# Will this change to a Trainium2 kernel pass its check?

The kernel runs 3 model parts in a row (sdxl, openelm, qwen317) on the 8 cores of one Trainium2 chip. It is written with Tile and Bass and kept as a source tree under src/, which a build step joins into one file. The check builds it, runs it in the instruction-level simulator with the race detector on, and compares the outputs with a reference. The source before the change passes.

## The change

~~~diff
--- a/src/openelm/hand_over.py
+++ b/src/openelm/hand_over.py
@@ -1,4 +1,3 @@
-from src.common.kernel import Act
 from src.common.order import section
 from src.common.outputs import to_rank_zero
 from src.openelm import qkv
--- a/src/qwen317/ffn.py
+++ b/src/qwen317/ffn.py
@@ -1,7 +1,7 @@
 from src.common.arena import BF16
 from src.common.banks import Banks
 from src.common.consts import vec
-from src.common.exchange import ALL, all_gather, send
+from src.common.exchange import all_gather, send
 from src.common.kernel import Act, Alu
 from src.common.matmul import accumulate, gated
 from src.common.order import section
--- a/src/sdxl/ln1.py
+++ b/src/sdxl/ln1.py
@@ -3,24 +3,17 @@
 from src.common.kernel import Act, Alu
 from src.common.warm import warm
 from src.sdxl.config import EPS
-def stats_dve(s, x, st, bn):
+def stats(s, x, st, bn):
     dve = s.dve
     for i in range(4):
         n = dve.did(dve.eng.bn_stats(out=bn[:, i, :], in_=x[:, 320 * i:320 * i + 320]))
     dve.wait(dve, n)
     return dve.did(dve.eng.bn_aggr(out=st[:, 0:2], in_=bn))
-def stats_act(s, x, st, junk):
-    act = s.act
-    act.wait(act, act.did(act.eng.activation(junk[:, :], x[:, :], Act.Copy, accum_out=st[:, 2:3])))
-    act.wait(act, act.did(act.eng.activation(st[:, 0:1], st[:, 2:3], Act.Copy, scale=-1.0 / 1280)))
-    return act.did(act.eng.activation(junk[:, :], x[:, :], Act.Square, bias=st[:, 0:1], accum_out=st[:, 1:2]))
-def normalize(s, x, xn, st, by_act, n):
-    act, dve = s.act, s.dve
-    r = st[:, 3:4]
-    act.wait(act if by_act else dve, n)
-    act.wait(act, act.did(act.eng.activation(r, st[:, 1:2], Act.Ln, scale=1.0 / 1280 if by_act else 1.0, bias=s.k.eps[EPS])))
-    dve.wait(act, act.did(act.eng.activation(r, r, Act.Exp, scale=-0.5)))
-    return dve.did(dve.eng.tensor_scalar(out=xn[:, :], in0=x[:, :], scalar1=st[:, 0:1], scalar2=r, op0=Alu.add if by_act else Alu.subtract, op1=Alu.mult))
+def rstd(s, st, n):
+    act, r = s.act, st[:, 2:3]
+    act.wait(s.dve, n)
+    act.wait(act, act.did(act.eng.activation(r, st[:, 1:2], Act.Ln, bias=s.k.eps[EPS])))
+    return act.did(act.eng.activation(r, r, Act.Exp, scale=-0.5))
 def turn(s, normed):
     k, t, pe, act, dve = s.k, s.k.t, s.pe, s.act, s.dve
     banks = t.banks("ln1", "turned")
@@ -43,14 +36,17 @@
             ready[kk] = dve, dve.did(dve.eng.tensor_scalar(out=out, in0=src, scalar1=g, scalar2=b, op0=Alu.mult, op1=Alu.add))
     return {kk: ready[kk] for kk in (4, 0, 5, 6, 1, 7, 2, 8, 3, 9)}
 def run(s):
-    t, st = s.k.t, s.k.t["st1"]
+    t, st, dve = s.k.t, s.k.t["st1"], s.dve
     s.act.eng.preload_act_table_set("natural_log_exp_and_others")
     copy = turn_vectors(s, 0, t.bank("ln1", "vectors"))
     warm(s, 10, "ln1")
-    a = stats_dve(s, t["x0"], st[:, 0:4], st[:, 16:40].rearrange("p (a b) -> p a b", b=6))
-    b = stats_act(s, t["x1"], st[:, 4:8], t["junk"])
-    normed = [normalize(s, t["x0"], t["xn0"], st[:, 0:4], False, a)]
-    s.dve.wait(s.dve, copy())
-    normed.append(normalize(s, t["x1"], t["xn1"], st[:, 4:8], True, b))
+    found = [rstd(s, st[:, 4 * j:4 * j + 4], stats(s, t[f"x{j}"], st[:, 4 * j:4 * j + 4], st[:, 8 + 24 * j:32 + 24 * j].rearrange("p (a b) -> p a b", b=6)))
+             for j in range(2)]
+    normed = []
+    for j in range(2):
+        dve.wait(s.act, found[j])
+        normed.append(dve.did(dve.eng.tensor_scalar(out=t[f"xn{j}"][:, :], in0=t[f"x{j}"][:, :], scalar1=st[:, 4 * j:4 * j + 1],
+                                                    scalar2=st[:, 4 * j + 2:4 * j + 3], op0=Alu.subtract, op1=Alu.mult)))
+    dve.wait(dve, copy())
     return turn(s, normed)
 
--- a/src/sdxl/plan.py
+++ b/src/sdxl/plan.py
@@ -38,7 +38,6 @@
     ("y0R", 166912, [128, 8, 640], BF16, "s_ffn", "e_ffn"),
     *((f"x{j}", 156672 + 2560 * j, [128, 1280], BF16, "setup", "s_self") for j in range(2)),
     *((f"xn{j}", 161792 + 2560 * j, [128, 1280], BF16, "s_self", "s_self") for j in range(2)),
-    ("junk", 146432, [128, 1280], BF16, "s_self", "s_self"),
     ("st1", 132608, [128, 64], F32, "s_self", "s_self"),
     ("st2", 132864, [128, 30], F32, "s_self", "s_self"),
     ("hT", 177152, [128, 10, 256], BF16, "s_self", "s_self"),
--- a/src/sdxl/qkv.py
+++ b/src/sdxl/qkv.py
@@ -30,7 +30,7 @@
             cols = slice(128 * i, 128 * i + m)
             project("q", i, m, HALF, lambda kk: t["s_wq"][:, kk, cols], hT, (dve, act)[i % 2], t["qT"][0:m, i, :], SCALE)
         s.finished(s.pe, "s_wq", "s_wk", "s_wv", "hT", "xn0", "xn1", "ident", "vstage0")
-        s.finished(act, "qT", "hT", "junk", "st1", "vecs0", "epsc", "x1", *k.pair)
+        s.finished(act, "qT", "hT", "st1", "vecs0", "epsc", *k.pair)
         s.finished(dve, "qT", "hT", "st1", "vecs0", "x0", "x1", "xn0", "xn1", *k.pair)
 def exchange(k):
     t = k.t
~~~

## Review

The diff moves both layer-norm statistics of src/sdxl/ln1.py to one engine and drops the tile junk. This look is to find out what src/sdxl/ln1.py does before the change: which engine reads and writes st1, x0, x1, xn0 and xn1, and where each wait stands.

~~~text
$ cat -n src/sdxl/ln1.py | sed -n '1,60p'
1	from src.common.arena import BF16
2	from src.common.consts import turn_vectors, vec
3	from src.common.kernel import Act, Alu
4	from src.common.warm import warm
5	from src.sdxl.config import EPS
6	def stats_dve(s, x, st, bn):
7	    dve = s.dve
8	    for i in range(4):
9	        n = dve.did(dve.eng.bn_stats(out=bn[:, i, :], in_=x[:, 320 * i:320 * i + 320]))
10	    dve.wait(dve, n)
11	    return dve.did(dve.eng.bn_aggr(out=st[:, 0:2], in_=bn))
12	def stats_act(s, x, st, junk):
13	    act = s.act
14	    act.wait(act, act.did(act.eng.activation(junk[:, :], x[:, :], Act.Copy, accum_out=st[:, 2:3])))
15	    act.wait(act, act.did(act.eng.activation(st[:, 0:1], st[:, 2:3], Act.Copy, scale=-1.0 / 1280)))
16	    return act.did(act.eng.activation(junk[:, :], x[:, :], Act.Square, bias=st[:, 0:1], accum_out=st[:, 1:2]))
17	def normalize(s, x, xn, st, by_act, n):
18	    act, dve = s.act, s.dve
19	    r = st[:, 3:4]
20	    act.wait(act if by_act else dve, n)
21	    act.wait(act, act.did(act.eng.activation(r, st[:, 1:2], Act.Ln, scale=1.0 / 1280 if by_act else 1.0, bias=s.k.eps[EPS])))
22	    dve.wait(act, act.did(act.eng.activation(r, r, Act.Exp, scale=-0.5)))
23	    return dve.did(dve.eng.tensor_scalar(out=xn[:, :], in0=x[:, :], scalar1=st[:, 0:1], scalar2=r, op0=Alu.add if by_act else Alu.subtract, op1=Alu.mult))
24	def turn(s, normed):
25	    k, t, pe, act, dve = s.k, s.k.t, s.pe, s.act, s.dve
26	    banks = t.banks("ln1", "turned")
27	    views = [b.bitcast(BF16).rearrange("p (k n) -> p k n", k=4) for b in banks]
28	    turned, ready = {}, {}
29	    for j in range(2):
30	        pe.wait(dve, normed[j])
31	        for kk in range(10):
32	            inst = pe.eng.transpose(views[kk // 4][:, kk % 4, 128 * j:128 * j + 128], t[f"xn{j}"][:, 256 * (kk // 2) + kk % 2:256 * (kk // 2) + 256:2], t["ident"][:, :])
33	            if kk % 4 == 3 or kk == 9:
34	                turned[kk // 4] = pe.did(inst)
35	    for kk in range(10):
36	        out, src = t["hT"][:, kk, :], views[kk // 4][:, kk % 4, :]
37	        g, b = (vec(k, name, 5 * (kk % 2) + kk // 2) for name in ("sdxl_g_a", "sdxl_b_a"))
38	        if kk < 4:
39	            act.wait(pe, turned[kk // 4])
40	            ready[kk] = act, act.did(act.eng.activation(out, src, Act.Identity, bias=b, scale=g))
41	        else:
42	            dve.wait(pe, turned[kk // 4])
43	            ready[kk] = dve, dve.did(dve.eng.tensor_scalar(out=out, in0=src, scalar1=g, scalar2=b, op0=Alu.mult, op1=Alu.add))
44	    return {kk: ready[kk] for kk in (4, 0, 5, 6, 1, 7, 2, 8, 3, 9)}
45	def run(s):
46	    t, st = s.k.t, s.k.t["st1"]
47	    s.act.eng.preload_act_table_set("natural_log_exp_and_others")
48	    copy = turn_vectors(s, 0, t.bank("ln1", "vectors"))
49	    warm(s, 10, "ln1")
50	    a = stats_dve(s, t["x0"], st[:, 0:4], st[:, 16:40].rearrange("p (a b) -> p a b", b=6))
51	    b = stats_act(s, t["x1"], st[:, 4:8], t["junk"])
52	    normed = [normalize(s, t["x0"], t["xn0"], st[:, 0:4], False, a)]
53	    s.dve.wait(s.dve, copy())
54	    normed.append(normalize(s, t["x1"], t["xn1"], st[:, 4:8], True, b))
55	    return turn(s, normed)
~~~

The old code waited on copy() between the two normalize steps; the new code takes st1 columns 8 to 32 and 32 to 56 for bn and waits on copy() last. This look is to find out which tiles of src/sdxl/plan.py lie at st1, x0, x1, xn0, xn1 and at the bytes of junk, and in which stages they live.

~~~text
$ cat -n src/sdxl/plan.py | sed -n '1,75p'
1	from src.common.arena import F32, BF16
2	BANKS = {
3	    "ln1": [("turned", (0, 1, 2), ()), ("vectors", (7,), ()), ("spare", (6,), ())],
4	    "qkv": [("spare", (6,), ()), ("k", (4, 5, 6), ("spare",)), ("v", (7, 0), ()), ("q", (1, 2, 3), ())],
5	    "attn": [("scores", (0, 1), ()), ("turned", (2, 3), ()), ("mixed", (4, 5, 6), ()), ("spare", (7,), ())],
6	    "cross_kv": [("rows", (0, 1, 2, 3), ()), ("mem", (6, 7), ()), ("rows2", (4, 5, 6, 7), ("mem",)), ("product", (4,), ("rows2",))],
7	    "rows": [("sums", (0, 1), ()), ("small", (2,), ()), ("turned", (3,), ()), ("vectors", (7,), ()), ("spare", (6,), ())],
8	    "cross": [("queries", (4, 5), ()), ("keys_turned", (7, 6), ()), ("queries_turned", (6,), ("keys_turned",)), ("scores", (0, 1, 2), ()),
9	              ("turned", (4, 5, 3), ("queries",)), ("spare", (7,), ("keys_turned",)),
10	              ("mixed", (6, 7), ("keys_turned", "queries_turned", "spare")), ("next", (0, 1), ("scores",))],
11	    "ffn": [("spare", (7,), ()), ("ring", tuple(range(8)), ("spare",))],
12	    "sum": [("sums", (6, 7), ()), ("spare", (4,), ())],
13	}
14	REGIONS = [
15	    ("s_wq", 0, [128, 10, 320], BF16, "setup", "s_self"),
16	    ("s_wk", 6400, [128, 10, 320], BF16, "setup", "s_self"),
17	    ("s_wv", 12800, [128, 10, 320], BF16, "setup", "s_self"),
18	    ("s_wckv", 19200, [128, 2, 16, 160], BF16, "setup", "s_ckv"),
19	    ("s_wo", 29440, [128, 12, 1280], BF16, "setup", "s_oproj"),
20	    ("s_wcq", 60160, [128, 10, 1280], BF16, "setup", "s_cq"),
21	    ("s_wco", 85760, [128, 10, 1280], BF16, "setup", "s_rows"),
22	    ("s_wg", 0, [128, 10, 640], BF16, "s_mix", "s_ffn"),
23	    ("s_wu", 12800, [128, 10, 640], BF16, "s_mix", "s_ffn"),
24	    ("s_wdn", 111360, [128, 5, 1280], BF16, "s_mix", "s_ffn"),
25	    ("permS", 130304, [128, 128], BF16, "setup", "e_in"),
26	    ("stl", 132352, [128, 20], F32, "s_rows", "s_rows"),
27	    ("resid", 133376, [128, 640], F32, "s_oproj", "end"),
28	    ("rows6", 166912, [2, 6, 640], BF16, "setup", "s_rows"),
29	    ("row_down", 135936, [2, 640], BF16, "setup", "e_in"),
30	    ("norm4", 161792, [128, 4, 640], BF16, "s_ckv", "s_rows"),
31	    ("xg", 199680, [128, 640], F32, "s_rows", "s_rows"),
32	    ("mixR", 139776, [128, 3, 256], BF16, "s_ckv", "s_rows"),
33	    ("ckR", 141312, [128, 8, 160], BF16, "s_ckv", "s_rows"),
34	    ("cvR", 143872, [128, 8, 160], BF16, "s_ckv", "s_rows"),
35	    ("h3Ra", 146432, [128, 8, 320], BF16, "s_ag", "s_ffn"),
36	    ("h3Rb", 151552, [128, 8, 320], BF16, "s_ag", "s_ffn"),
37	    ("rsR", 156672, [128, 8, 640], BF16, "s_rs", "e_in"),
38	    ("y0R", 166912, [128, 8, 640], BF16, "s_ffn", "e_ffn"),
39	    *((f"x{j}", 156672 + 2560 * j, [128, 1280], BF16, "setup", "s_self") for j in range(2)),
40	    *((f"xn{j}", 161792 + 2560 * j, [128, 1280], BF16, "s_self", "s_self") for j in range(2)),
41	    ("junk", 146432, [128, 1280], BF16, "s_self", "s_self"),
42	    ("st1", 132608, [128, 64], F32, "s_self", "s_self"),
43	    ("st2", 132864, [128, 30], F32, "s_self", "s_self"),
44	    ("hT", 177152, [128, 10, 256], BF16, "s_self", "s_self"),
45	    ("qT", 187392, [128, 3, 256], BF16, "s_self", "s_self"),
46	    ("kTo", 188928, [128, 3, 256], BF16, "s_self", "s_self"),
47	    ("kTr", 190464, [128, 3, 256], BF16, "s_self", "s_self"),
48	    ("vo", 192000, [128, 2, 320], BF16, "s_self", "s_self"),
49	    ("vr", 193280, [128, 2, 320], BF16, "s_self", "s_self"),
50	    ("P", 194560, [128, 4, 512], BF16, "s_self", "s_self"),
51	    ("PT", 198656, [128, 2, 4, 256], BF16, "s_self", "s_self"),
52	    ("mixS", 202752, [128, 8, 3, 32], BF16, "setup", "s_ckv"),
53	    ("xr", 204800, [128, 640], BF16, "setup", "s_oproj"),
54	    ("mem", 111360, [128, 2048], BF16, "setup", "s_ckv"),
55	    ("memT", 115456, [128, 16, 128], BF16, "s_ckv", "s_ckv"),
56	    ("ckvS", 146432, [128, 320], BF16, "s_ckv", "s_ckv"),
57	    ("ckT", 179712, [128, 10, 128], BF16, "s_rows", "s_rows"),
58	    ("c_xn", 182272, [128, 640], BF16, "s_rows", "s_rows"),
59	    ("h2T", 183552, [128, 10, 64], BF16, "s_rows", "s_rows"),
60	    ("cq", 184832, [128, 640], BF16, "s_rows", "s_rows"),
61	    ("cqT", 186112, [128, 10, 64], BF16, "s_rows", "s_rows"),
62	    ("cmT", 187392, [128, 10, 64], BF16, "s_rows", "s_rows"),
63	    ("cP", 194560, [128, 10, 128], BF16, "s_rows", "s_rows"),
64	    ("cPT", 197120, [128, 10, 128], BF16, "s_rows", "s_rows"),
65	    ("stc", 132864, [128, 32], F32, "s_rows", "s_rows"),
66	    ("f_xn", 177152, [128, 640], BF16, "s_rows", "s_rows"),
67	    ("h3S", 178432, [128, 10, 64], BF16, "s_rows", "s_ag"),
68	    ("hid", 187392, [128, 5, 512], BF16, "s_ffn", "s_ffn"),
69	    ("gel", 192512, [128, 2, 512], BF16, "s_ffn", "s_ffn"),
70	    *((f"rsS{m}", 194560 + 2560 * m, [128, 1280], BF16, "s_ffn", "s_rs") for m in range(4)),
71	    ("y0", 204800, [128, 640], BF16, "e_in", "e_ffn"),
72	]
~~~

The st1 columns reach 56 of 64, so 132608 plus 256 bytes ends at 132864, where st2 starts. The diff also drops junk and x1 from a finished call in src/sdxl/qkv.py. This look is to find out what the finished lines there name.

~~~text
$ cat -n src/sdxl/qkv.py | sed -n '1,65p'
1	from src.common.exchange import to_sibling
2	from src.common.matmul import accumulate
3	from src.common.order import section
4	from src.common.warm import warm
5	from src.sdxl import ln1
6	from src.sdxl.config import HALF, HEADS, SCALE, SLOTS
7	def run(k):
8	    t = k.t
9	    with section(k, "qkv") as s:
10	        act, dve, pool = s.act, s.dve, s.pool
11	        s.finished(pool, "kTo")
12	        pool.did(pool.eng.memset(t["kTo"][64:128, 2, :], 0.0))
13	        ready = ln1.run(s)
14	        warm(s, 2, "qkv")
15	        hT = lambda kk: t["hT"][:, kk, :]
16	        def project(what, i, m, n, lhs, rhs, lane, out, scale=None):
17	            ps = t.bank("qkv", what, i)[0:m, 0:n]
18	            lane.take(s.pe, accumulate(s, ps, lhs, rhs, ready, ready=ready), out, ps, scale)
19	        for i, m in enumerate(SLOTS):
20	            cols = slice(128 * i, 128 * i + m)
21	            project("k", i, m, HALF, lambda kk: t["s_wk"][:, kk, cols], hT, (act, dve)[i % 2], t["kTo"][0:m, i, :])
22	        s.ready(act, act.n, t["kTo"])
23	        s.ready(dve, dve.n, t["kTo"])
24	        for j in range(2):
25	            project("v", j, 128, 64 * HEADS, lambda kk: t["hT"][:, kk, 128 * j:128 * j + 128], lambda kk: t["s_wv"][:, kk, :],
26	                    (dve, act)[j], t["vo"][:, j, :])
27	        s.ready(act, act.n, t["vo"])
28	        s.ready(dve, dve.n, t["vo"])
29	        for i, m in enumerate(SLOTS):
30	            cols = slice(128 * i, 128 * i + m)
31	            project("q", i, m, HALF, lambda kk: t["s_wq"][:, kk, cols], hT, (dve, act)[i % 2], t["qT"][0:m, i, :], SCALE)
32	        s.finished(s.pe, "s_wq", "s_wk", "s_wv", "hT", "xn0", "xn1", "ident", "vstage0")
33	        s.finished(act, "qT", "hT", "junk", "st1", "vecs0", "epsc", "x1", *k.pair)
34	        s.finished(dve, "qT", "hT", "st1", "vecs0", "x0", "x1", "xn0", "xn1", *k.pair)
35	def exchange(k):
36	    t = k.t
37	    to_sibling(k, "siblings", [(t["kTr"], t["kTo"]), (t["vr"], t["vo"])])
~~~

The finished lines of act and dve in src/sdxl/qkv.py (33 and 34) both name x1 before the change. This look is to find out what turn_vectors and copy() in src/common/consts.py wait for.

~~~text
$ cat -n src/common/consts.py | sed -n '1,80p'
1	from src.common.arena import F32, BF16
2	from src.common.kernel import Alu
3	VECTORS = {"sdxl_g_a": (0, 5, 256, 2), "sdxl_b_a": (0, 5, 256, 2), "sdxl_b_gate": (1, 5, 128, 1), "sdxl_b_up": (1, 5, 128, 1),
4	           "openelm_g_a": (1, 4, 384, 3), "openelm_g_m": (1, 4, 384, 3), "qwen317_g_m": (1, 4, 512, 4)}
5	def places(group):
6	    out, a, b = {}, 0, 0
7	    for name, (g, rows, width, tiles) in VECTORS.items():
8	        if g == group:
9	            out[name] = (a, b)
10	            a, b = a + width, b + rows * tiles
11	    return out
12	REGIONS = [
13	    ("ident", 130048, [128, 128], BF16, "setup", "end"),
14	    ("pair2", 130560, [128, 128], F32, "setup", "end"),
15	    ("pair4", 131072, [128, 128], F32, "setup", "end"),
16	    ("vecs0", 131584, [128, 20], F32, "s_self", "s_self"),
17	    ("vecs1", 131680, [128, 50], F32, "s_rows", "end"),
18	    ("vstage0", 209152, [5, 512], BF16, "setup", "s_self"),
19	    ("vstage1", 206080, [5, 1536], BF16, "setup", "s_rows"),
20	    ("epsc", 211904, [128, 2], F32, "setup", "end"),
21	    ("lanes2", 132096, [2, 128], BF16, "setup", "e_in"),
22	    ("identf", 211968, [128, 128], F32, "setup", "end"),
23	]
24	def make(s):
25	    t, pool = s.k.t, s.pool
26	    identf = t["identf"]
27	    s.k.eps = {}
28	    n = pool.did(pool.eng.memset(identf[:, :], 1.0))
29	    for i, e in enumerate((1e-5, 1e-6)):
30	        s.k.eps[e] = t["epsc"][:, i:i + 1]
31	        pool.did(pool.eng.memset(s.k.eps[e], e))
32	    pool.wait(pool, n)
33	    pool.wait(pool, pool.did(pool.eng.affine_select(out=identf[:, :], in_=identf[:, :], pattern=[[-1, 128]], compare_op=Alu.is_equal, fill=0.0,
34	                                                    base=0, channel_multiplier=1)))
35	    pool.did(pool.eng.tensor_copy(t["ident"][:, :], identf[:, :]))
36	    pool.did(pool.eng.memset(t["mixS"][:], 0.0))
37	    lanes = t["lanes2"]
38	    n = pool.did(pool.eng.memset(lanes[:], 1.0))
39	    for sign, base in ((1, 0), (-1, 63)):
40	        pool.wait(pool, n)
41	        n = pool.did(pool.eng.affine_select(out=lanes[:], in_=lanes[:], pattern=[[sign, 128]], compare_op=Alu.is_ge, fill=0.0, base=base, channel_multiplier=-64 * sign))
42	    s.finished(pool, identf, t["ident"], t["epsc"], t["mixS"], lanes)
43	def make_pairs(s):
44	    t, pool = s.k.t, s.pool
45	    identf, pair2, pair4 = t["identf"], t["pair2"], t["pair4"]
46	    do = lambda inst: pool.wait(pool, pool.did(inst))
47	    do(pool.eng.tensor_tensor(out=pair2[:, 0:64], in0=identf[:, 0:64], in1=identf[:, 64:128], op=Alu.add))
48	    do(pool.eng.tensor_tensor(out=pair4[:, 0:32], in0=pair2[:, 0:32], in1=pair2[:, 32:64], op=Alu.add))
49	    do(pool.eng.tensor_scalar(out=pair2[:, 0:64], in0=pair2[:, 0:64], scalar1=0.5, scalar2=None, op0=Alu.mult))
50	    pool.did(pool.eng.tensor_copy(pair2[:, 64:128], pair2[:, 0:64]))
51	    for q in range(1, 4):
52	        pool.did(pool.eng.tensor_copy(pair4[:, 32 * q:32 * q + 32], pair4[:, 0:32]))
53	    s.finished(pool, identf, pair2, pair4)
54	def make_orders(s):
55	    t, pool = s.k.t, s.pool
56	    identf = t["identf"]
57	    pool.did(pool.eng.tensor_copy(t["permS"][:, :].rearrange("p (c m t) -> p c m t", c=2, m=4), identf[:, :].rearrange("p (m c t) -> p c m t", m=4, c=2)))
58	    pool.did(pool.eng.tensor_copy(t["permE"][:, :].rearrange("p (q m t) -> p q m t", q=4, m=2), identf[:, :].rearrange("p (m q t) -> p q m t", m=2, q=4)))
59	    pool.did(pool.eng.tensor_copy(t["pickQ"][:, :].rearrange("p (q t) -> p q t", q=4), identf[:, :].rearrange("p (q e) -> p q e", q=4)[:, :, 0:16]))
60	    s.finished(pool, identf, t["permS"], t["permE"], t["pickQ"])
61	def small_loads(k, group):
62	    out, stage = [], k.t[f"vstage{group}"]
63	    for name, (a, _) in places(group).items():
64	        _, rows, width, _ = VECTORS[name]
65	        out.append((stage, stage[0:rows, a:a + width], k.ins[name].rearrange("(r n) -> r n", r=rows)))
66	    return out
67	def turn_vectors(s, group, bank):
68	    t, ps, last = s.k.t, bank.bitcast(BF16), 0
69	    for name, (a, b) in places(group).items():
70	        _, rows, width, tiles = VECTORS[name]
71	        for i in range(tiles):
72	            col = b + rows * i
73	            inst = s.pe.eng.transpose(ps[:, 8 * last:8 * last + rows], t[f"vstage{group}"][0:rows, a + i:a + width:tiles], t["ident"][0:rows, 0:rows])
74	            last += 1
75	    m = s.pe.did(inst)
76	    def copy():
77	        s.dve.wait(s.pe, m)
78	        n, last = 0, 0
79	        for name, (a, b) in places(group).items():
80	            _, rows, width, tiles = VECTORS[name]
~~~

This look is to find out how Lane.wait, did, finished and close in src/common/order.py order engines.

~~~text
$ cat -n src/common/order.py | sed -n '1,65p'
1	from contextlib import contextmanager
2	from concourse import mybir
3	class Lane:
4	    def __init__(self, name, eng, sem):
5	        self.name, self.eng, self.sem = name, eng, sem
6	        self.start()
7	    def start(self):
8	        self.n, self.seen = 0, {}
9	    def did(self, inst):
10	        inst.then_inc(self.sem, 1)
11	        self.n += 1
12	        return self.n
13	    def wait(self, lane, n=None):
14	        n = lane.n if n is None else n
15	        if self.seen.get(lane.name, 0) < n:
16	            self.eng.wait_ge(lane.sem, n)
17	            self.seen[lane.name] = n
18	    def copy(self, out, src, scale=None):
19	        if self.name == "act":
20	            return self.did(self.eng.copy(out, src) if scale is None else self.eng.activation(out, src, mybir.ActivationFunctionType.Copy, scale=scale))
21	        if scale is None:
22	            return self.did(self.eng.tensor_copy(out, src))
23	        return self.did(self.eng.tensor_scalar(out=out, in0=src, scalar1=scale, scalar2=None, op0=mybir.AluOpType.mult))
24	    def take(self, pe, n, out, src, scale=None):
25	        self.wait(pe, n)
26	        return self.copy(out, src, scale)
27	class Section:
28	    def __init__(self, k, done):
29	        self.k, self.done, self.last = k, done, []
30	        self.pe, self.act, self.dve, self.pool = (k.lanes[n] for n in ("pe", "act", "dve", "pool"))
31	        for lane in k.lanes.values():
32	            lane.start()
33	    def ready(self, lane, n, *tensors):
34	        self.done.setdefault((lane.sem, n), []).extend(t[:] for t in tensors)
35	    def finished(self, lane, *tensors):
36	        self.last.append((lane, [self.k.t[t] if isinstance(t, str) else t for t in tensors]))
37	    def close(self):
38	        for lane, tensors in self.last:
39	            self.ready(lane, lane.n, *tensors)
40	@contextmanager
41	def section(k, name):
42	    done = {}
43	    with k.tc.tile_critical(name=name, done=done):
44	        s = Section(k, done)
45	        yield s
46	        s.close()
~~~

The vector copy starts with a DVE wait on the PE transposes, as lines 76 and 77 of src/common/consts.py show. This look is to find out what the rest of copy() writes and returns, and what vec reads.

~~~text
$ cat -n src/common/consts.py | sed -n '76,110p'
76	    def copy():
77	        s.dve.wait(s.pe, m)
78	        n, last = 0, 0
79	        for name, (a, b) in places(group).items():
80	            _, rows, width, tiles = VECTORS[name]
81	            src = ps[:, 8 * last:8 * (last + tiles)].rearrange("p (i n) -> p i n", n=8)[:, :, 0:rows]
82	            n = s.dve.did(s.dve.eng.tensor_copy(t[f"vecs{group}"][:, b:b + rows * tiles].rearrange("p (i n) -> p i n", n=rows), src))
83	            last += tiles
84	        return n
85	    return copy
86	def vec(k, name, i=0, n=1):
87	    group = VECTORS[name][0]
88	    col = places(group)[name][1]
89	    return k.t[f"vecs{group}"][:, col + i:col + i + n]
~~~

Lines 76 to 83 of src/common/consts.py have DVE write vecs0 in copy(); lines 37 to 40 of src/sdxl/ln1.py have Act read vecs0 after its wait on PE, and PE waits on normed in line 30. This look is to find out what warm in src/common/warm.py puts on PE, and whether it waits on a lane.

~~~text
$ cat -n src/common/warm.py | sed -n '1,20p'
1	def warm(s, n, stage):
2	    ident = s.k.t["ident"]
3	    moving = ident[:, :].unsqueeze(1).broadcast_to([128, 4, 128])
4	    bank = s.k.t.bank(stage, "spare")
5	    for _ in range(n):
6	        s.pe.eng.matmul(bank, ident[:, :], moving, start=True, stop=True)
~~~

Lines 1 to 6 of src/common/warm.py have PE matmuls and no wait. Which pages in docs describe tile_critical?

~~~text
$ grep -rnE 'race|in order|tile_critical|critical' docs
(library or docs, not printed)
~~~

The Tile page under programming-models has a Critical sections part. Which lines of that page speak of tile_critical and the done map?

~~~text
$ grep -rnE 'done=|tile_critical|Critical sections' docs/trainium-docs/programming-models/02-tile.md
(library or docs, not printed)
~~~

The page says that Tile puts no waits between the instructions of a body, and that with a done map it shares the order with the kernel; that was in 02-tile.md near line 118 and 147. This look is to find out the rules from line 116 on about entry waits and left-out tensors.

~~~text
$ cat -n docs/trainium-docs/programming-models/02-tile.md | sed -n '116,172p'
(library or docs, not printed)
~~~

Besides ln1 the diff removes the import of Act from src/openelm/hand_over.py and of ALL from src/qwen317/ffn.py. Does a grep of hand_over.py alone show a use of Act?

~~~text
$ grep -rnE '\bAct\b' src/openelm/hand_over.py
1:from src.common.kernel import Act
~~~

The second file with a dropped import is src/qwen317/ffn.py. Does a grep of that file alone show a use of ALL beyond its import?

~~~text
$ grep -rnE '\bALL\b' src/qwen317/ffn.py
4:from src.common.exchange import ALL, all_gather, send
~~~

Neither file uses the dropped import beyond its import line. Old counts: normed 6, copy 7 and 8, normed 9. New counts: normed 11 and 12, copy 13 and 14.

## Verdict

1. The change moves the x1 statistics from Act to DVE, drops junk, and moves the wait on copy() behind both normalize steps.
2. Bytes: bn uses st1 columns 8 to 56 of 64, within 132608 + 64*4 = 132864. Nothing new lies at junk's bytes.
3. x1: With a done map, Tile makes a body instruction wait for earlier work on its tensors, DVE's read of x1 included; src/sdxl/qkv.py line 34 still lists x1 for DVE.
4. Counts: bn_stats and bn_aggr give 5 and 10. DVE waits for Act counts 2 and 4.
5. vecs0: DVE writes it in copy(), src/common/consts.py line 82. Act reads it as bias and scale, src/sdxl/ln1.py line 40, behind a PE wait (line 39). Before, copy() took counts 7 and 8, DVE waited on 8, and the second normalize was 9; PE waited on 9 (line 30), so Act was ordered after copy().
6. Now normalize takes 11 and 12 and copy() 13 and 14. PE waits on 12, Act waits on PE; neither waits on 14 before line 40. Tile puts no wait between the instructions of one body. This weighs most and likely fires: a data race on vecs0.
7. The dropped imports have no further use in their files.

Forecast: data race.

## The check

~~~text
tile_stack_sdxl_openelm_qwen317.py: 40 modules, 1567 lines
E   concourse.bass_interp.WorkerRaceCondition: Worker process crashed during simulation: 1 (exit code 1), 2 (exit code 1), 3 (exit code 1), 4 (exit code 1), 5 (exit code 1), 6 (exit code 1), 7 (exit code 1), 8 (exit code 1)
E   Worker 1 raised bass_rust.RaceCondition: Single-core race (core 0)
E   READ(timed_kernel/vecs0_104) without proper synchronization with prior op WRITE(timed_kernel/vecs0_104) which is DVE instruction #14, but this READ is only synchronized with DVE instructions through #12.
E   Prior Instruction I-337 : DVE TensorCopy out=[dt.float32@timed_kernel/vecs0_104_set+10:[[20, 128], [1, 10]]] in=[dt.bfloat16@pair3_set+1040:[[2048, 128], [8, 2], [1, 5]]]  update:S[lane_dve]++1 layer=timed_kernel
E   Current Instruction I-362 : ACT Activation wait:S[lane_pe]>=5 out=[dt.bfloat16@timed_kernel/hT_141_set:[[2560, 128], [1, 256]]] in=[dt.bfloat16@pair0_set:[[2048, 128], [1, 256]], dt.float32@timed_kernel/vecs0_104_set+10:[[20, 128], [1, 1]], dt.float32@timed_kernel/vecs0_104_set:[[20, 128], [1, 1]], 0] func=ActivationFunctionType.Identity  update:S[lane_act]++1 layer=timed_kernel
E   Prior WRITE AP: PhysicalAccessPattern(ap=[[20, 128], [1, 10]], offset=10, dtype=dt.float32, dynamic_ap_info=None, memref='timed_kernel/vecs0_104', memsetref='timed_kernel/vecs0_104_set', shape_register=None, bass_ap=None)
E   Current READ AP: PhysicalAccessPattern(ap=[[20, 128], [1, 1]], offset=10, dtype=dt.float32, dynamic_ap_info=None, memref='timed_kernel/vecs0_104', memsetref='timed_kernel/vecs0_104_set', shape_register=None, bass_ap=None)
E   Shadow view of prior WRITE:65
E   Shadow view of current READ:108
E   Prior Instruction Traceback:
E     File "test_sim_stack_sdxl_openelm_qwen317.py", line 1161, in test_tile_stack_sdxl_openelm_qwen317
E       _rtest()
E     File "test_sim_stack_sdxl_openelm_qwen317.py", line 867, in test_tile_stack_sdxl_openelm_qwen317
E       _ret = tile_stack_sdxl_openelm_qwen317_kernel(tc, ins, outs)
E     File "src/main.py:32, in tile_stack_sdxl_openelm_qwen317_kernel
E       sdxl_qkv__run(k)
E     File "src/sdxl/qkv.py:13, in sdxl_qkv__run
E       ready = sdxl_ln1__run(s)
E     File "src/sdxl/ln1.py:50, in sdxl_ln1__run
E       dve.wait(dve, copy())
E     File "src/common/consts.py:82, in copy
E       n = s.dve.did(s.dve.eng.tensor_copy(t[f"vecs{group}"][:, b:b + rows * tiles].rearrange("p (i n) -> p i n", n=rows), src))
E   Current Instruction Traceback:
E     File "test_sim_stack_sdxl_openelm_qwen317.py", line 1161, in test_tile_stack_sdxl_openelm_qwen317
E       _rtest()
E     File "test_sim_stack_sdxl_openelm_qwen317.py", line 867, in test_tile_stack_sdxl_openelm_qwen317
E       _ret = tile_stack_sdxl_openelm_qwen317_kernel(tc, ins, outs)
E     File "src/main.py:32, in tile_stack_sdxl_openelm_qwen317_kernel
E       sdxl_qkv__run(k)
E     File "src/sdxl/qkv.py:13, in sdxl_qkv__run
E       ready = sdxl_ln1__run(s)
E     File "src/sdxl/ln1.py:51, in sdxl_ln1__run
E       return sdxl_ln1__turn(s, normed)
E     File "src/sdxl/ln1.py:33, in sdxl_ln1__turn
E       ready[kk] = act, act.did(act.eng.activation(out, src, common_kernel__Act.Identity, bias=b, scale=g))
E   caused by RuntimeError: in instruction I-362: OpDebugInfo(OpDebugInfoData { op_name: None, tensorizer_id: None, filename: Some("tile_stack_sdxl_openelm_qwen317.py"), lineno: Some(1302), bass_funcname: Some("sdxl_ln1__turn"), kernel_name: Some("test_tile_stack_sdxl_openelm_qwen317:timed_kernel"), 
E   (The other workers' errors are in this exception's `raised`, and on stderr.)
1 failed
~~~

## Finding the cause

The run reports the race: the Act read of vecs0 column 10 is ordered after DVE through 12, the write is DVE instruction 14. This look is to find out where the lines of run stand in the changed src/sdxl/ln1.py, and whether Act or DVE waits stand between them.

~~~text
$ cat -n src/sdxl/ln1.py | sed -n '1,60p'
1	from src.common.arena import BF16
2	from src.common.consts import turn_vectors, vec
3	from src.common.kernel import Act, Alu
4	from src.common.warm import warm
5	from src.sdxl.config import EPS
6	def stats(s, x, st, bn):
7	    dve = s.dve
8	    for i in range(4):
9	        n = dve.did(dve.eng.bn_stats(out=bn[:, i, :], in_=x[:, 320 * i:320 * i + 320]))
10	    dve.wait(dve, n)
11	    return dve.did(dve.eng.bn_aggr(out=st[:, 0:2], in_=bn))
12	def rstd(s, st, n):
13	    act, r = s.act, st[:, 2:3]
14	    act.wait(s.dve, n)
15	    act.wait(act, act.did(act.eng.activation(r, st[:, 1:2], Act.Ln, bias=s.k.eps[EPS])))
16	    return act.did(act.eng.activation(r, r, Act.Exp, scale=-0.5))
17	def turn(s, normed):
18	    k, t, pe, act, dve = s.k, s.k.t, s.pe, s.act, s.dve
19	    banks = t.banks("ln1", "turned")
20	    views = [b.bitcast(BF16).rearrange("p (k n) -> p k n", k=4) for b in banks]
21	    turned, ready = {}, {}
22	    for j in range(2):
23	        pe.wait(dve, normed[j])
24	        for kk in range(10):
25	            inst = pe.eng.transpose(views[kk // 4][:, kk % 4, 128 * j:128 * j + 128], t[f"xn{j}"][:, 256 * (kk // 2) + kk % 2:256 * (kk // 2) + 256:2], t["ident"][:, :])
26	            if kk % 4 == 3 or kk == 9:
27	                turned[kk // 4] = pe.did(inst)
28	    for kk in range(10):
29	        out, src = t["hT"][:, kk, :], views[kk // 4][:, kk % 4, :]
30	        g, b = (vec(k, name, 5 * (kk % 2) + kk // 2) for name in ("sdxl_g_a", "sdxl_b_a"))
31	        if kk < 4:
32	            act.wait(pe, turned[kk // 4])
33	            ready[kk] = act, act.did(act.eng.activation(out, src, Act.Identity, bias=b, scale=g))
34	        else:
35	            dve.wait(pe, turned[kk // 4])
36	            ready[kk] = dve, dve.did(dve.eng.tensor_scalar(out=out, in0=src, scalar1=g, scalar2=b, op0=Alu.mult, op1=Alu.add))
37	    return {kk: ready[kk] for kk in (4, 0, 5, 6, 1, 7, 2, 8, 3, 9)}
38	def run(s):
39	    t, st, dve = s.k.t, s.k.t["st1"], s.dve
40	    s.act.eng.preload_act_table_set("natural_log_exp_and_others")
41	    copy = turn_vectors(s, 0, t.bank("ln1", "vectors"))
42	    warm(s, 10, "ln1")
43	    found = [rstd(s, st[:, 4 * j:4 * j + 4], stats(s, t[f"x{j}"], st[:, 4 * j:4 * j + 4], st[:, 8 + 24 * j:32 + 24 * j].rearrange("p (a b) -> p a b", b=6)))
44	             for j in range(2)]
45	    normed = []
46	    for j in range(2):
47	        dve.wait(s.act, found[j])
48	        normed.append(dve.did(dve.eng.tensor_scalar(out=t[f"xn{j}"][:, :], in0=t[f"x{j}"][:, :], scalar1=st[:, 4 * j:4 * j + 1],
49	                                                    scalar2=st[:, 4 * j + 2:4 * j + 3], op0=Alu.subtract, op1=Alu.mult)))
50	    dve.wait(dve, copy())
51	    return turn(s, normed)
~~~

Those lines show that copy() stands at line 50 behind the loop of lines 46 to 49, with no Act or PE wait on its counts before line 33. The patch moves the wait on copy() ahead of the loop. Does the check pass with that order?

The message names vecs0: the Act activation of src/sdxl/ln1.py line 33 reads column 10, which the second tensor_copy of copy(), src/common/consts.py line 82, writes as DVE instruction 14. On DVE the statistics take counts 1 to 10, the two normalize steps 11 and 12, copy() 13 and 14. PE waits on 11 and 12 (line 23), and Act waits on PE count 5 (line 32), so Act is ordered after DVE through 12. Line 50, which the change put behind the normalize loop, holds only DVE back until 14. Before the change, copy() and its wait stood ahead of the second normalize, and PE's wait on that one carried copy() to Act.

~~~diff
--- a/src/sdxl/ln1.py
+++ b/src/sdxl/ln1.py
@@ -42,11 +42,11 @@
     warm(s, 10, "ln1")
     found = [rstd(s, st[:, 4 * j:4 * j + 4], stats(s, t[f"x{j}"], st[:, 4 * j:4 * j + 4], st[:, 8 + 24 * j:32 + 24 * j].rearrange("p (a b) -> p a b", b=6)))
              for j in range(2)]
+    dve.wait(dve, copy())
     normed = []
     for j in range(2):
         dve.wait(s.act, found[j])
         normed.append(dve.did(dve.eng.tensor_scalar(out=t[f"xn{j}"][:, :], in0=t[f"x{j}"][:, :], scalar1=st[:, 4 * j:4 * j + 1],
-                                                    scalar2=st[:, 4 * j + 2:4 * j + 3], op0=Alu.subtract, op1=Alu.mult)))
-    dve.wait(dve, copy())
+scalar2=st[:, 4 * j + 2:4 * j + 3], op0=Alu.subtract, op1=Alu.mult)))
     return turn(s, normed)
 
~~~

The check likely passes: copy() takes DVE counts 11 and 12, DVE waits on 12, the normalize steps take 13 and 14, and the PE wait on 14 orders the Act read of vecs0 after both copies.

~~~text
tile_stack_sdxl_openelm_qwen317.py: 40 modules, 1567 lines
Relative error of output 0 in the simulator: 4.839e-03
Relative error of output 1 in the simulator: 6.199e-03
Relative error of output 2 in the simulator: 7.310e-03
1 passed
~~~

The fix was run again with one part left out at a time (lines of the changed kernel):
- src/sdxl/ln1.py:45: needed; without it: E   concourse.bass_interp.WorkerFailure: Worker process crashed during simulation: 1 (exit code 1), 2 (exit code 1), 3 (exit code 1), 4 (exit code 1), 5 (exit code 1), 6 (exit code 1), 7 (exit code 1)
- src/sdxl/ln1.py:49: needed; without it: E   concourse.bass_interp.WorkerRaceCondition: Worker process crashed during simulation: 1 (exit code 1), 2 (exit code 1), 3 (exit code 1), 4 (exit code 1), 5 (exit code 1), 6 (exit code 1), 7 (exit c

## Why

In the changed src/sdxl/ln1.py, copy() follows both normalize steps. DVE counts these 11 and 12, and copy()'s two writes of vecs0 13 and 14. PE waits for 12 before its second set of transposes, and Act waits for lane_pe 5, so Act's activation in turn is ordered after DVE only through 12. The run raised RaceCondition on its read of vecs0 against DVE instruction 14. With copy() and its DVE wait ahead of the loop, the check passed. Both moved together, so the runs do not isolate the copy from the wait.

To carry away: Act's reads of vecs0 held where copy() and DVE's wait on it preceded the second normalize, whose count PE awaited before transposes that Act awaited; one raced where copy() followed both normalize steps.

Read before the verdict: src/sdxl/ln1.py:1-60, src/sdxl/plan.py:1-75, src/sdxl/qkv.py:1-65, src/common/consts.py:1-80, src/common/order.py:1-65, src/common/consts.py:76-110, src/common/warm.py:1-20, docs/trainium-docs/programming-models/02-tile.md:116-172.
